# Will this change to a Trainium2 kernel pass its check?

The kernel runs 3 model parts in a row (lintf, moonenc, read2) on the 8 cores of one Trainium2 chip. It is written with Tile and Bass and kept as a source tree under src/, which a build step joins into one file. The check builds it, runs it in the instruction-level simulator with the race detector on, and compares the outputs with a reference. The source before the change passes.

## The change

~~~diff
--- a/src/lintf/layer.py
+++ b/src/lintf/layer.py
@@ -41,7 +41,7 @@
     with exchange.open_(k, 2, t.part[1]) as cc:
         send_tiles(k, cc, t.part[1], t.yq)
 def total(k, t):
-    return other.Total(k, t)
+    other.total(k, t)
 def keep_rows(k, t):
     rows = k.nc.dram_tensor("y0_mine", [96, 1024], BF)
     for y0, cols in zip(t.y0, (slice(0, FIRST), slice(FIRST, WIDTH))):
--- a/src/lintf/plan.py
+++ b/src/lintf/plan.py
@@ -22,7 +22,7 @@
         ("w_dn", "moon", 54912, (128, 4, 1024), BF),
         *((f"h2A{c}", "flip", 32768 + 3072 * c, (128, 8, 2, 96), BF) for c in range(4)),
         ("hidT", "table", 0, (128, 4, 6, 128), BF),
-        ("part0", "flip", 0, (96, 8, 416), BF), ("part1", "flip", 6656, (96, 8, 608), BF),
+        ("part0", "flip", 0, (96, 8, 416), BF), ("part1", "moon", 0, (96, 8, 608), BF),
         ("sT", "live", 0, (128, 6, 2, 256), BF),
         ("qkT", "live", 6144, (128, 3, 768), BF),
         *((f"yp{i}", "live", 2048 * i, (128, 416), BF) for i in range(6)),
@@ -34,7 +34,7 @@
         ("res", "live", 13856, (96, 1024), F32),
         *((f"h2T{c}", "mail", 384 * c, (128, 2, 96), BF) for c in range(4)),
         ("h2", "live", 19616, (96, 1024), BF),
-        ("y0_0", "flip", 16384, (96, 416), BF), ("y0_1", "flip", 17216, (96, 608), BF),
+        ("y0_0", "mail", 0, (96, 416), BF), ("y0_1", "moon", 9984, (96, 608), BF),
     ])
     t.x = [getattr(t, f"x{i}") for i in range(6)]
     t.w = [t.w_q, t.w_k, t.w_v]
--- a/src/lintf/rest.py
+++ b/src/lintf/rest.py
@@ -1,5 +1,5 @@
 from src.common.arena import PSUM
-from src.common.core import counts
+from src.common.core import counts, touch, whole
 from src.common.products import product
 from src.lintf import finish
 from src.lintf.config import FIRST, HALF, TILES
@@ -27,18 +27,15 @@
         done[(k.e3, self.count)] = [t.hidT, t.w_dn, *(t.yq[i] for i in sorted(tiles)), *(k.banks[b] for b in BANKS)]
         if self.x is not None:
             done[(k.e1, 1)] = [self.x, t.y0[0]]
-class Total:
-    def __init__(self, k, t):
-        self.k, self.t = k, t
-    def fill(self):
+def total(k, t):
+    done = {}
+    with k.tc.tile_critical(name="lintf_rest", done=done):
+        touch(k.nc.vector, t.y0[1])
         for h in range(2):
-            finish.total(self.k, self.t, 1, h, BANKS[h]).then_inc(self.k.e2, 1)
-    def after(self):
-        for h in range(2):
-            self.k.nc.vector.wait_ge(self.k.e2, h + 1)
-            finish.add(self.k, self.t, 1, h, BANKS[h]).then_inc(self.k.e3, 1)
-    def end(self, done):
-        k, t = self.k, self.t
-        counts(done, (k.e2, 2))
-        done[(k.e3, 2)] = [t.y0[1], t.part[1], t.res, k.const.ones, k.const.b_mdown, k.const.ident, *(k.banks[b] for b in BANKS)]
+            finish.total(k, t, 1, h, BANKS[h]).then_inc(k.mm, 1)
+            k.nc.vector.wait_ge(k.mm, h + 1)
+            finish.add(k, t, 1, h, BANKS[h]).then_inc(k.mm_d, 1)
+        counts(done, (k.mm, 2))
+        done[(k.mm_d, 2)] = [t.y0[1], t.part[1], t.res, k.const.ones, k.const.b_mdown, k.const.ident, *(k.banks[b] for b in BANKS)]
+        whole(done)
 
--- a/src/moonenc/norm.py
+++ b/src/moonenc/norm.py
@@ -25,8 +25,6 @@
         put.then_inc((k.flip_a, k.flip_d)[g], 1)
     if beside:
         beside.after()
-    else:
-        warm.inline(k, PSUM["idle"], 2)
 def ready(k, left_a, left_d):
     k.nc.tensor.wait_ge(k.flip_a, left_a + 1)
     k.nc.tensor.wait_ge(k.flip_d, left_d + 1)
--- a/src/read2/gate.py
+++ b/src/read2/gate.py
@@ -1,18 +1,22 @@
 from src.common.arena import PSUM
-from src.common import constants, flips
+from src.common import constants, flips, warm
 from src.common.core import Act, Alu, counts, touch, whole
 from src.common.products import product
 from src.read2 import roots
 from src.read2.config import HID, KT, rows_of
-def fold(k, t):
-    done, gain = {}, constants.column(k, "read2_g_m")
-    with k.tc.tile_critical(name="read_fold", done=done):
+class Fold:
+    def __init__(self, k, t):
+        self.k, self.t = k, t
+    def fill(self):
+        warm.inline(self.k, PSUM["idle"], 13)
+    def after(self):
+        k, t, gain = self.k, self.t, constants.column(self.k, "read2_g_m")
         for kk in range(KT):
             n, w = rows_of(kk), t.w_gu[:, kk].rearrange("p j n -> p (j n)")
-            put = k.nc.gpsimd.tensor_scalar(w[:n], w[:n], gain[:n, kk:kk + 1], None, op0=Alu.mult)
-        k.nc.gpsimd.memset(t.hf[:, KT - 1:, :], 0.0).then_inc(k.e0, 1)
-        done[(k.e0, 1)] = [t.w_gu, t.hf, k.const.cols]
-        whole(done)
+            put = k.nc.vector.tensor_scalar(w[:n], w[:n], gain[:n, kk:kk + 1], None, op0=Alu.mult)
+        put.then_inc(k.e3, 1)
+    def end(self, done):
+        done[(self.k.e3, 1)] = [self.t.w_gu, self.k.const.cols]
 def hidden(k, t):
     nc, ps = k.nc, k.banks[PSUM["read.gate"]]
     roots.squares(k, t, t.xA[:])
--- a/src/read2/layer.py
+++ b/src/read2/layer.py
@@ -2,7 +2,7 @@
 from src.common.core import BF
 from src.read2 import enter, gate, gather, merge, readout
 def fold(k, t):
-    gate.fold(k, t)
+    return gate.Fold(k, t)
 def clear(k, t):
     merge.clear(k, t)
 def enter_and_share(k, t, x):
--- a/src/read2/merge.py
+++ b/src/read2/merge.py
@@ -1,15 +1,16 @@
 from src.common.arena import PSUM
 from src.common import flips, softmax, warm
 from src.common.core import Alu, AX, counts, touch, whole
-from src.read2.config import WIDTH
+from src.read2.config import KT, WIDTH
 BANKS = PSUM["read.merge"]
 def clear(k, t):
     done = {}
     with k.tc.tile_critical(name="read_clear", done=done):
         for one in t.oA:
             k.nc.gpsimd.memset(one[:], 0.0)
+        k.nc.gpsimd.memset(t.hf[:, KT - 1:, :], 0.0)
         k.nc.gpsimd.memset(t.stA[:], 1.0).then_inc(k.e0, 1)
-        done[(k.e0, 1)] = [*t.oA, t.stA]
+        done[(k.e0, 1)] = [*t.oA, t.stA, t.hf]
         whole(done)
 def weights(k, t):
     nc = k.nc
--- a/src/schedule.py
+++ b/src/schedule.py
@@ -42,17 +42,17 @@
     moonenc.attend_and_share(k, mt, 0, 4)
     table.run(k, rt, 4)
     moonenc.finish(k, mt, 0, 0, lintf.rest(k, lt, 6))
-    lintf.share_rest(k, lt)
-    n = weights.run("load_table5", n, moonenc_plan.qkvo_loads(mt, ins, 1) + dn1 + tables[:2] + tables[5:], pace=4)
-    moonenc.enter_and_share(k, mt, 1, mt.x, lintf.total(k, lt))
-    y0 = lintf.keep_rows(k, lt)
+    n = weights.run("load_table5", n, moonenc_plan.qkvo_loads(mt, ins, 1) + dn1 + tables[:2], pace=4)
+    moonenc.enter_and_share(k, mt, 1, mt.x)
     table.run(k, rt, 0)
     moonenc.attend_and_share(k, mt, 1, 4)
     table.run(k, rt, 1)
-    moonenc.finish(k, mt, 1, 0)
-    n = weights.run("load_read", n, read2_plan.mlp_loads(rt, ins), pace=5)
-    read2.fold(k, rt)
+    n = weights.run("load_read", n, read2_plan.mlp_loads(rt, ins) + tables[5:], pace=5)
+    moonenc.finish(k, mt, 1, 0, read2.fold(k, rt))
+    lintf.share_rest(k, lt)
     read2.enter_and_share(k, rt, mt.x)
+    lintf.total(k, lt)
+    y0 = lintf.keep_rows(k, lt)
     read2.clear(k, rt)
     moonenc.round_rows(k, mt)
     read2.gate_and_share(k, rt)
~~~

## Review

The diff moves the lintf total, the second share, the read2 fold and several tiles (part1, y0_0, y0_1). This look is to find out how src/schedule.py orders the layers before the change, and which tile plans and loads stand around the moved lines.

~~~text
$ cat -n src/schedule.py | sed -n '1,80p'
1	from src.common import constants, core, norms, own, stream
2	from src.lintf import fold
3	from src.lintf import layer as lintf
4	from src.lintf import plan as lintf_plan
5	from src.moonenc import layer as moonenc
6	from src.moonenc import plan as moonenc_plan
7	from src.read2 import layer as read2
8	from src.read2 import plan as read2_plan
9	from src.read2 import table
10	def run(tc, ins, outs):
11	    k = core.Core(tc)
12	    k.const, k.norm, k.own = constants.place(k), norms.place(k), own.place(k)
13	    lt, mt, rt = lintf_plan.place(k), moonenc_plan.place(k), read2_plan.place(k)
14	    with tc.manual_schedule():
15	        program(k, lt, mt, rt, ins, outs)
16	    k.close()
17	def program(k, lt, mt, rt, ins, outs):
18	    weights = stream.Stream(k)
19	    tables = read2_plan.table_loads(rt, ins)
20	    n = weights.run("load_first", 0, lintf_plan.first_loads(lt, ins), queues=lintf_plan.FIRST_QUEUES)
21	    norms.prepare(k)
22	    constants.prepare(k)
23	    fold.selectors(k, lt)
24	    own.prepare(k)
25	    small = constants.late_loads(k.const, ins) + moonenc_plan.angle_loads(mt, ins)
26	    n = weights.run("load_lintf", n, lintf_plan.later_loads(lt, ins) + moonenc_plan.qkvo_loads(mt, ins, 0) + small)
27	    lintf.attend_and_share(k, lt)
28	    constants.turn_late(k)
29	    lintf.fold_up(k, lt, 5)
30	    lintf.project_and_share(k, lt)
31	    moonenc.heads(k, mt)
32	    moonenc.tables(k, mt)
33	    (up0, dn0), (up1, dn1) = (moonenc_plan.mlp_loads(mt, ins, l) for l in range(2))
34	    n = weights.run("load_moon0", n, up0 + dn0 + tables[2:3], pace=1)
35	    lintf.expand_and_share(k, lt, 10)
36	    table.run(k, rt, 2)
37	    lintf.finish(k, lt)
38	    n = weights.run("load_table3", n, tables[3:5], pace=2)
39	    moonenc.enter_and_share(k, mt, 0, lt.y0[0], lintf.rest(k, lt, 0, mt.x))
40	    table.run(k, rt, 3)
41	    n = weights.run("load_moon1", n, up1, pace=3)
42	    moonenc.attend_and_share(k, mt, 0, 4)
43	    table.run(k, rt, 4)
44	    moonenc.finish(k, mt, 0, 0, lintf.rest(k, lt, 6))
45	    lintf.share_rest(k, lt)
46	    n = weights.run("load_table5", n, moonenc_plan.qkvo_loads(mt, ins, 1) + dn1 + tables[:2] + tables[5:], pace=4)
47	    moonenc.enter_and_share(k, mt, 1, mt.x, lintf.total(k, lt))
48	    y0 = lintf.keep_rows(k, lt)
49	    table.run(k, rt, 0)
50	    moonenc.attend_and_share(k, mt, 1, 4)
51	    table.run(k, rt, 1)
52	    moonenc.finish(k, mt, 1, 0)
53	    n = weights.run("load_read", n, read2_plan.mlp_loads(rt, ins), pace=5)
54	    read2.fold(k, rt)
55	    read2.enter_and_share(k, rt, mt.x)
56	    read2.clear(k, rt)
57	    moonenc.round_rows(k, mt)
58	    read2.gate_and_share(k, rt)
59	    table.run(k, rt, 5)
60	    read2.sum_and_share(k, rt)
61	    halves = [(y0[:, 512 * c:512 * c + 512], outs[0][:, 512 * c:512 * c + 512]) for c in range(2)]
62	    read2.read_and_share(k, rt, halves, (mt.y1[:], outs[1]), 7)
63	    read2.finish(k, rt, outs[2], 30)
~~~

The order in src/schedule.py was shown: the old program shares the rest at line 45, totals inside enter_and_share at line 47 and folds at line 54 after moonenc.finish of layer 1. This look is to find which offsets and regions the tiles of src/lintf/plan.py take.

~~~text
$ cat -n src/lintf/plan.py | sed -n '1,75p'
1	from src.common.core import BF, F32
2	def place(k):
3	    t = k.arena.place_all("lintf", [
4	        *((f"x{i}", "table", 2048 * i, (128, 1024), BF) for i in range(6)),
5	        ("xT", "table", 12288, (128, 8, 768), BF),
6	        *((f"w_{n}", "table", 24576 + 2048 * j, (128, 8, 128), BF) for j, n in enumerate("qkv")),
7	        ("high", "table", 30720, (6, 384), BF),
8	        ("pairs", "table", 31488, (6, 384), BF),
9	        ("rows", "table", 32256, (6, 6, 128), BF),
10	        ("six", "table", 33792, (128, 6, 6), BF),
11	        ("b6", "table", 33888, (128, 8, 6), BF),
12	        ("sel", "table", 34016, (128, 12), BF), ("low", "table", 34048, (6, 1), F32), ("one", "table", 34080, (128, 1), F32),
13	        ("e", "table", 39936, (128, 3, 256), F32),
14	        ("w_g", "table", 43008, (128, 8, 3, 128), BF),
15	        ("qk", "table", 33792 + 320, (128, 3, 384), BF),
16	        ("g_row", "table", 36864, (1, 1024), BF), ("b_row", "table", 50688, (1, 1024), BF), ("b_qkv", "table", 52736, (1, 384), BF),
17	        ("state", "table", 53504, (128, 2, 65), BF),
18	        ("g_cols", "const", 1440, (128, 8), F32),
19	        ("w_o", "flip", 0, (128, 8, 1024), BF),
20	        ("w_up", "flip", 16384, (128, 8, 512), BF),
21	        ("b_up", "flip", 54272, (128, 4), F32),
22	        ("w_dn", "moon", 54912, (128, 4, 1024), BF),
23	        *((f"h2A{c}", "flip", 32768 + 3072 * c, (128, 8, 2, 96), BF) for c in range(4)),
24	        ("hidT", "table", 0, (128, 4, 6, 128), BF),
25	        ("part0", "flip", 0, (96, 8, 416), BF), ("part1", "flip", 6656, (96, 8, 608), BF),
26	        ("sT", "live", 0, (128, 6, 2, 256), BF),
27	        ("qkT", "live", 6144, (128, 3, 768), BF),
28	        *((f"yp{i}", "live", 2048 * i, (128, 416), BF) for i in range(6)),
29	        *((f"yq{i}", "table", 46080 + 1216 * i, (128, 608), BF) for i in range(6)),
30	        ("va", "flip", 51200, (128, 6, 2, 65), BF),
31	        ("mix", "live", 13856, (128, 6, 128), BF),
32	        ("mixT", "mail", 0, (128, 8, 6, 16), BF),
33	        ("mixA", "mail", 1856, (128, 8, 96), BF),
34	        ("res", "live", 13856, (96, 1024), F32),
35	        *((f"h2T{c}", "mail", 384 * c, (128, 2, 96), BF) for c in range(4)),
36	        ("h2", "live", 19616, (96, 1024), BF),
37	        ("y0_0", "flip", 16384, (96, 416), BF), ("y0_1", "flip", 17216, (96, 608), BF),
38	    ])
39	    t.x = [getattr(t, f"x{i}") for i in range(6)]
40	    t.w = [t.w_q, t.w_k, t.w_v]
41	    t.y0 = [t.y0_0, t.y0_1]
42	    t.h2A, t.h2T = [t.h2A0, t.h2A1, t.h2A2, t.h2A3], [t.h2T0, t.h2T1, t.h2T2, t.h2T3]
43	    t.yp, t.yq = ([getattr(t, f"{name}{i}") for i in range(6)] for name in ("yp", "yq"))
44	    t.part = [t.part0, t.part1]
45	    return t
46	def first_loads(t, ins):
47	    rows = [(t.g_row, t.g_row[:], ins["lintf_g_a"].rearrange("(o n) -> o n", o=1)), (t.b_row, t.b_row[:], ins["lintf_b_a"].rearrange("(o n) -> o n", o=1))]
48	    x = [(t.x[i], t.x[i][:], ins["lintf_x"][128 * i:128 * i + 128, :]) for i in range(6)]
49	    w = [(t.w[j], t.w[j][:], ins["lintf_w_" + n].rearrange("(p k) n -> p k n", p=128)) for j, n in enumerate("qkv")]
50	    own = [(t.b_qkv, t.b_qkv[:, 128 * j:128 * j + 128], ins["lintf_b_" + n].rearrange("(o n) -> o n", o=1)) for j, n in enumerate("qkv")]
51	    return [*rows, w[0], w[1], w[2], x[1], x[0], *own, *x[2:]]
52	FIRST_QUEUES = (0, 1, 0, 1, 0, 1) + 8 * (0,)
53	def later_loads(t, ins):
54	    loads = []
55	    for w, n, order, parts in ((t.w_o, "w_o", "(k p)", 4), (t.w_up, "w_mup", "(p k)", 2), (t.w_dn, "w_mdown", "(k p)", 2)):
56	        src = ins["lintf_" + n].rearrange(f"{order} n -> p k n", p=128)
57	        step = src.shape[1] // parts
58	        loads += [(w, w[:, c * step:(c + 1) * step, :], src[:, c * step:(c + 1) * step, :]) for c in range(parts)]
59	    return loads
~~~

The tiles of src/lintf/plan.py are named against regions such as flip, moon, mail, live and table. This look is to find where the table loads and the read2 tiles lie in src/read2/plan.py.

~~~text
$ cat -n src/read2/plan.py | sed -n '1,80p'
1	from src.common.core import BF, F32
2	from src.read2.config import GROUP, GROUPS, PAIRS
3	def place(k):
4	    t = k.arena.place_all("read", [
5	        *((f"tab{q}", "table", 9216 * q, (128, 8, 576), BF) for q in range(PAIRS)),
6	        *((f"wide{q}", "flip", 9216 * q, (128, 4, 1024), BF) for q in range(PAIRS)),
7	        *((f"last{q}", "flip", 9216 * q + 8192, (128, 512), BF) for q in range(PAIRS)),
8	        ("P", "moon", 0, (128, 3, 512), BF),
9	        ("PT", "moon", 3072, (128, 3, 4, 128), BF),
10	        ("acc", "moon", 6144, (128, 576), F32),
11	        ("o", "mail", 0, (128, 576), BF),
12	        ("st", "mail", 1152, (128, 2), F32),
13	        ("diag", "moon", 9600, (128, 8, 128), BF),
14	        ("w_gu", "moon", 16640, (128, 5, 2, 192), BF),
15	        ("w_dn", "moon", 20480, (96, 2, 640), BF),
16	        ("x2", "moon", 23040, (16, 640), BF),
17	        ("sg", "moon", 24320, (128, 192), F32),
18	        ("hid", "moon", 25088, (128, 192), BF),
19	        ("hidT", "moon", 25472, (96, 2, 128), BF),
20	        ("xT", "mail", 1664, (128, 5, 16), BF),
21	        ("xA", "mail", 1856, (128, 8, 5, 16), BF),
22	        ("xK", "moon", 27424, (128, 5, 128), BF),
23	        ("sq", "moon", 28704, (128, 5, 128), BF),
24	        ("yT", "mail", 0, (128, 8, 5, 16), BF),
25	        ("yA", "moon", 31264, (128, 8, 5, 16), BF),
26	        ("z", "moon", 32544, (128, 5, 16), F32),
27	        ("zT", "mail", 1664, (128, 5, 16), BF),
28	        ("hA", "mail", 1856, (128, 8, 5, 16), BF),
29	        ("hf", "moon", 34304, (128, 6, 128), BF),
30	        ("mx", "moon", 35840, (128, GROUPS), F32),
31	        ("sums", "moon", 35904, (128, GROUPS), F32),
32	        ("neg", "moon", 35968, (128, 4), F32),
33	        ("alpha", "moon", 36000, (128, 4), F32),
34	        ("wt", "moon", 36128, (128, 8), F32),
35	        ("all", "moon", 36160, (128, 8), F32),
36	        ("tiny", "moon", 36192, (128, 4), F32),
37	        ("ms", "moon", 36224, (128, 1), F32),
38	        ("rstd", "moon", 36256, (128, 1), F32),
39	        *((f"oA{g}", "moon", 41600 + 2304 * g, (128, 2, 576), BF) for g in range(4)),
40	        ("stA", "moon", 50816, (128, 8, 2), F32),
41	        ("res", "mail", 0, (128, 576), BF),
42	    ])
43	    t.oA = [getattr(t, f"oA{g}") for g in range(4)]
44	    for name in ("tab", "wide", "last"):
45	        setattr(t, name, [getattr(t, f"{name}{q}") for q in range(PAIRS)])
46	    return t
47	def mlp_loads(t, ins):
48	    out = []
49	    for j, n in enumerate(("w_gate", "w_up")):
50	        src = ins["read2_" + n]
51	        out.append((t.w_gu, t.w_gu[:, :4, j, :], src[:512].rearrange("(k p) n -> p k n", p=128)))
52	        out.append((t.w_gu, t.w_gu[:64, 4, j, :], src[512:]))
53	    src = ins["read2_w_down"].rearrange("(k p) n -> p k n", p=96)
54	    return out + [(t.w_dn, t.w_dn[:, :, :576], src), (t.w_dn, t.w_dn[:, :, 576:], src[:, :, 512:])]
55	def table_loads(t, ins):
56	    rows = 2 * GROUP
57	    return [(t.tab[q], t.tab[q][:], ins["read2_table"][rows * q:rows * q + rows].rearrange("(p b) n -> p b n", p=128)) for q in range(PAIRS)]
~~~

The change puts the new part1 at moon 0 and y0_1 at moon 9984. This look is to find the placements of the moon and live tiles and the load lists in src/moonenc/plan.py.

~~~text
$ cat -n src/moonenc/plan.py | sed -n '1,70p'
1	from src.common.core import BF, F32
2	from src.moonenc.config import KP
3	def place(k):
4	    rows = [(f"w_{n}{l}", "moon", 3328 * j, (KP, 4, 416), BF) for j, n in enumerate("qkv") for l in range(2)]
5	    rows += [(f"w_o{l}", "moon", 9984, (52, 8, 416), BF) for l in range(2)]
6	    for l in range(2):
7	        at = 16640 + 24960 * l
8	        rows += [
9	            (f"w_up{l}", "moon", at, (KP + 1, 4, 1664), BF),
10	            (f"w_dn{l}", "moon", at + 13312, (128, 13, 416), BF),
11	            (f"b_dn{l}", "moon", at + 24128, (1, 416), BF),
12	        ]
13	    return k.arena.place_all("moon", rows + [
14	        ("pT", "live", 0, (128, 4608), BF),
15	        ("turn", "live", 0, (96, 4, 8, 16, 2), F32),
16	        ("out", "live", 4096, (52, 8, 3, 96), BF),
17	        ("vB", "live", 4608, (52, 768), BF),
18	        ("gT", "live", 0, (128, 13, 96), BF),
19	        ("got", "live", 17952, (128, 8, 3, 96), BF),
20	        ("kB", "flip", 51200, (128, 768), BF),
21	        ("qB", "flip", 52736, (128, 768), BF),
22	        ("V", "flip", 54304, (128, 6, 53), BF),
23	        ("mix", "live", 9216, (128, 6, 52), BF),
24	        ("mixT", "live", 9856, (52, 8, 96), BF),
25	        ("hd_k", "live", 9216, (96, 8, 52), BF),
26	        ("hd_q", "live", 10048, (96, 8, 52), BF),
27	        ("mixA", "live", 11392, (52, 8, 96), BF),
28	        ("h", "live", 12928, (96, 416), BF),
29	        ("hT", "live", 24896, (128, 4, 96), BF),
30	        ("x", "live", 22848, (96, 416), F32),
31	        ("nm", "live", 24512, (128, 6), BF),
32	        ("inv", "live", 24544, (128, 6), F32),
33	        ("tab", "live", 24576, (96, 2, 16, 2), F32),
34	        ("raw", "live", 22848, (128, 6, 2, 16), BF),
35	        ("y1", "live", 12928, (96, 416), BF),
36	    ])
37	def weight(t, name, l):
38	    return getattr(t, f"{name}{l}")
39	def qkvo_loads(t, ins, l):
40	    out = []
41	    for n in "kqv":
42	        w = weight(t, f"w_{n}", l)
43	        out.append((w, w[:], ins[f"moonenc_w_{n}"][l].rearrange("(p k) n -> p k n", p=KP)))
44	    w = weight(t, "w_o", l)
45	    return out + [(w, w[:], ins["moonenc_w_o"][l].rearrange("(h e) n -> e h n", h=8))]
46	def mlp_loads(t, ins, l):
47	    up, dn, bd = (weight(t, n, l) for n in ("w_up", "w_dn", "b_dn"))
48	    return [
49	        (up, up[:KP], ins["moonenc_w_up"][l].rearrange("(p k) n -> p k n", p=KP)),
50	        (up, up[KP:, 3, :], ins["moonenc_b_up"][l].rearrange("(o n) -> o n", o=1)),
51	    ], [
52	        (dn, dn[:], ins["moonenc_w_down"][l].rearrange("(k p) n -> p k n", p=128)),
53	        (bd, bd[:], ins["moonenc_b_down"][l].rearrange("(o n) -> o n", o=1)),
54	    ]
55	def angle_loads(t, ins):
56	    return [(t.raw, t.raw[:, :, j, :], ins[n].rearrange("(i p) n -> p i n", p=128)) for j, n in enumerate(("moonenc_cos", "moonenc_sin"))]
~~~

The schedule moves both share_rest and total past the second moonenc.finish. This look is to find what src/lintf/layer.py sends, and which tiles its shares use.

~~~text
$ cat -n src/lintf/layer.py | sed -n '1,70p'
1	from src.common import exchange, warm
2	from src.common.core import BF, whole
3	from src.lintf import attend, fold, mlp, outproj
4	from src.lintf import finish as last
5	from src.lintf import rest as other
6	from src.lintf.config import FIRST, WIDTH
7	def attend_and_share(k, t):
8	    attend.run(k, t)
9	    with exchange.open_(k, 1, t.mixA) as cc:
10	        gain = exchange.scatter(cc, 0, t.mixA[:], t.mixT[:].rearrange("p s i a -> p s (i a)"), "R p S t -> S p R t")
11	        exchange.arrived(cc, 0, gain, t.mixA)
12	def fold_up(k, t, idle):
13	    done = {}
14	    with k.tc.tile_critical(name="lintf_fold", done=done):
15	        warm.inline(k, 3, idle)
16	        fold.up(k, t)
17	        fold.up_uses(k, t, done)
18	        whole(done)
19	def project_and_share(k, t):
20	    with exchange.open_(k, 5, *t.h2A) as cc:
21	        outproj.run(k, t)
22	        gains = {c: exchange.gather(cc, c, t.h2A[c][:], t.h2T[c][:], "R p k t -> S p R k t", sent=4) for c in mlp.ORDER}
23	        for c in mlp.ORDER:
24	            exchange.arrived(cc, c, gains[c], t.h2A[c])
25	        exchange.left(k, cc, 4, 4, *t.h2T)
26	def expand_and_share(k, t, idle):
27	    with exchange.open_(k, 2, t.part[0]) as cc:
28	        mlp.run(k, t, idle)
29	        send_tiles(k, cc, t.part[0], t.yp)
30	def send_tiles(k, cc, part, tiles):
31	    gain = 0
32	    for i, rows in enumerate(tiles):
33	        gain += exchange.scatter(cc, 0, part[16 * i:16 * i + 16], rows[:], "R (S a) n -> S a R n", sent=1)
34	    exchange.arrived(cc, 0, gain, part)
35	    exchange.left(k, cc, 1, len(tiles), *tiles)
36	def finish(k, t):
37	    last.first(k, t)
38	def rest(k, t, first, x=None):
39	    return other.Groups(k, t, first, x)
40	def share_rest(k, t):
41	    with exchange.open_(k, 2, t.part[1]) as cc:
42	        send_tiles(k, cc, t.part[1], t.yq)
43	def total(k, t):
44	    return other.Total(k, t)
45	def keep_rows(k, t):
46	    rows = k.nc.dram_tensor("y0_mine", [96, 1024], BF)
47	    for y0, cols in zip(t.y0, (slice(0, FIRST), slice(FIRST, WIDTH))):
48	        k.nc.sync.dma_start(out=rows[:, cols], in_=y0[:])
49	    return rows
~~~

The lines place read2 tab5 at table 46080 to 55296 and the lintf yq tiles at table 46080 plus 1216 times i; the changed schedule loads tab5 before share_rest sends yq. This look is to find how src/common/stream.py issues and paces a load.

~~~text
$ cat -n src/common/stream.py | sed -n '1,60p'
1	from src.common.core import whole
2	RING = 16
3	class Stream:
4	    def __init__(self, k):
5	        self.k = k
6	        self.ring = [k.tc.alloc_semaphore(f"load{r}") for r in range(RING)]
7	    def run(self, name, first, loads, pace=0, queues=(0,)):
8	        k, done = self.k, {}
9	        with k.tc.tile_critical(name=name, done=done):
10	            if pace:
11	                k.nc.sync.wait_ge(k.pace, pace)
12	            for n, (tensor, dst, src) in enumerate(loads):
13	                slot, turn = (first + n) % RING, n // RING
14	                queue = (k.nc.sync, k.nc.scalar)[queues[n % len(queues)]]
15	                if turn:
16	                    queue.wait_ge(self.ring[slot], 16 * turn)
17	                queue.dma_start(out=dst, in_=src).then_inc(self.ring[slot], 16)
18	                done[(self.ring[slot], 16 * turn + 16)] = [tensor]
19	            whole(done)
20	        return first + len(loads)
~~~

Line 42 of src/lintf/layer.py sends yq inside exchange.open_ with part1 named as the receiver. This look is to find what src/common/exchange.py waits for before a remote write and how it releases the sent tiles.

~~~text
$ cat -n src/common/exchange.py | sed -n '1,80p'
1	from concourse import mybir
2	from concourse.replica_groups import get_cc_xor_peer_info
3	CORES = [list(range(8))]
4	BITS = mybir.dt.uint16
5	def open_(k, sems, *buffers):
6	    return k.tc.collective(replica_groups=CORES, shared_outs=[b[:] for b in buffers], sems=sems)
7	def gather(cc, n, into, source, pattern, sent=None):
8	    return cc.remote_dma_broadcast_einops(into, source, remote_sem=cc.sems[n], repeat=pattern, local_sem=cc.sems[sent] if sent else None)
9	def scatter(cc, n, into, source, pattern, sent=None):
10	    return cc.remote_dma_broadcast_einops(into, source, remote_sem=cc.sems[n], rearrange=pattern, local_sem=cc.sems[sent] if sent else None)
11	def to_first(k, cc, *sends):
12	    peers = {}
13	    for arm in k.tc.SwitchCoreId([mybir.EngineType.Pool]):
14	        rank = arm.logical % 8
15	        for r in range(8):
16	            peers[r] = get_cc_xor_peer_info(arm.logical - rank + r, r, node_id_4=arm.node_id_4)
17	        mine = peers[rank]
18	        for sems, buffers, source in sends:
19	            group = 8 // len(buffers)
20	            cc.remote_dma(buffers[rank // group][:, rank % group].bitcast(BITS), source[:].bitcast(BITS), remote_sem=cc.sems[sems[rank // group]],
21	                          pid=mine.peer_pid, routing_id=mine.peer_routing_id, dma_engine_mask=mine.peer_dma_mask)
22	        if rank == 0:
23	            for sems, buffers, _ in sends:
24	                group = 8 // len(buffers)
25	                for g, (n, buffer) in enumerate(zip(sems, buffers)):
26	                    gain = sum(peers[r].peer_dma_mask.bit_count() for r in range(group * g, group * g + group))
27	                    cc.wait_inc(cc.sems[n], gain, acquire=[buffer[:]])
28	def arrived(cc, n, gain, *buffers):
29	    cc.wait_inc(cc.sems[n], gain, acquire=[b[:] for b in buffers])
30	def left(k, cc, n, sends, *sources):
31	    cc.wait_inc(cc.sems[n], sends * k.nc.gpsimd.remote_dma_broadcast_local_sem_inc, acquire_for_writing=[s[:] for s in sources],
32	                block_collective=True)
33	def release(cc, n, *buffers):
34	    return cc.remote_sem_update_broadcast(cc.sems[n], release=[b[:] for b in buffers]).ins.remote_sem_inc()
35	def credited(cc, n, gain):
36	    cc.wait_inc(cc.sems[n], gain, block_collective=True)
37	def rows_in_pieces(k, cc, first, slot, pieces, other, room):
38	    views = [view(slot, source) for source, _ in pieces]
39	    arrived(cc, first, gather(cc, first, views[0], pieces[0][0], "R p n -> S R p n"), slot)
40	    beside = view(room, other[0])
41	    arrived(cc, first + 1, gather(cc, first + 1, beside, other[0], "R p n -> S R p n"), room)
42	    store_rows(k, views[0], pieces[0][1])
43	    credit = release(cc, first + 2, slot)
44	    store_rows(k, beside, other[1])
45	    credited(cc, first + 2, credit)
46	    arrived(cc, first + 3, gather(cc, first + 3, views[1], pieces[1][0], "R p n -> S R p n"), slot)
47	    store_rows(k, views[1], pieces[1][1])
48	def view(slot, source):
49	    rows, width = source.shape
50	    return slot.rearrange("r n -> (r n)")[:8 * rows * width].rearrange("(r p n) -> r p n", r=8, p=rows)
51	def store_rows(k, every, out):
52	    rows = out.rearrange("(i r a) n -> i r a n", i=6, r=8)
53	    for i in range(6):
54	        k.nc.sync.dma_start(out=rows[i], in_=every[:, 16 * i:16 * i + 16, :])
~~~

The libraries hold the rules for memory dependences, and docs/ describes Tile; neither has been shown on overlap yet. This look is to find which pages and lines of docs/ speak of tensors that share bytes, of overlap or of unwritten reads.

~~~text
$ grep -rnE 'overlap|uninit|unwritten|another tensor|aliase?s?\b|same bytes|clobber' docs
(library or docs, not printed)
~~~

The grep in docs/ pointed to docs/trainium-docs/programming-models/02-tile.md, lines 154 to 180, on aliases at shared bytes and on handshakes. This look is to find what Tile orders for such aliases.

~~~text
$ cat -n docs/trainium-docs/programming-models/02-tile.md | sed -n '140,190p'
(library or docs, not printed)
~~~

Line 154 of docs/trainium-docs/programming-models/02-tile.md says which tensors count as aliases. This look is to find where lib/concourse handles bytes lost to an overlapping buffer.

~~~text
$ grep -rnE 'check_uninitialized_reads|overlap.kill|[Uu]ninitialized (read|memory)|reads? (of )?uninitialized|is_initialized|mark_init|InvalidRead|killed' lib/concourse
(library or docs, not printed)
~~~

This look is to find how lib/concourse/bass_interp_rust.pyi, pointed to at lines 453 and 919, describes reads of initialised bytes and overlapping buffers.

~~~text
$ grep -rnE 'initiali|overlap|alias|another|kill|stale|unwritten' lib/concourse/bass_interp_rust.pyi
(library or docs, not printed)
~~~

Whether the second share or total has a conflict of its own still depends on what read2.enter_and_share touches in mail and moon. This look is to find which tiles src/read2/enter.py reads and writes between share_rest and total.

~~~text
$ cat -n src/read2/enter.py | sed -n '1,60p'
1	from src.common.arena import PSUM
2	from src.common import flips
3	from src.common.core import Act, counts, touch, whole
4	from src.read2.config import KT, LAST, OWN, WIDTH
5	def run(k, t, x):
6	    nc, done, c, b = k.nc, {}, k.const, k.banks
7	    with k.tc.tile_critical(name="read_enter", done=done):
8	        nc.scalar.preload_act_table(Act.Silu)
9	        touch(nc.scalar, t.x2)
10	        touch(nc.vector, t.x2, t.xT)
11	        nc.vector.tensor_copy(t.x2[:, :416], x[:OWN, :]).then_inc(k.e0, 1)
12	        nc.scalar.copy(t.x2[:, 416:WIDTH], x[:OWN, :160])
13	        nc.scalar.copy(t.x2[:, WIDTH:], x[:OWN, 96:160]).then_inc(k.e1, 1)
14	        nc.tensor.wait_ge(k.e0, 1)
15	        nc.tensor.wait_ge(k.e1, 1)
16	        flips.flip(k, PSUM["read.enter"], [t.x2[:, 128 * n:128 * n + 128] for n in range(KT)], OWN).then_inc(k.flip, 1)
17	        nc.vector.wait_ge(k.flip, 1)
18	        flips.copy_out(nc.vector, t.xT[:].rearrange("p k a -> p (k a)"), k.half(PSUM["read.enter"])[:, :KT * OWN]).then_inc(k.flip_d, 1)
19	        counts(done, (k.e0, 1), (k.e1, 1), (k.flip, 1))
20	        done[(k.flip_d, 1)] = [t.xT, t.x2, x, c.ident, b[0]]
21	        whole(done)
22	assert WIDTH - 512 == LAST
~~~

Line 462 of lib/concourse/bass_interp_rust.pyi says that a read of another tensor's bytes raises by default, and src/read2/enter.py touches x2, xT and x, away from part1 and yq. Does the changed kernel stop at the read of yq by share_rest, after tab5 was loaded over it?

## Verdict

1. The change moves lintf.share_rest behind the second moonenc.finish and puts tables[5:] into load_read, ahead of it.
2. src/lintf/plan.py line 29 places yq at table 46080 + 1216*i, ending at 46080 + 6*1216 = 53376. src/read2/plan.py line 5 places tab5 at 9216*5 = 46080, 9216 bytes long. tab5 covers all six yq tiles.
3. Before, share_rest (src/schedule.py line 45) read yq ahead of load_table5 (line 46), and left() in src/common/exchange.py held later writes until the sends had gone.
4. Now load_read comes first. The load likely waits for the writes of yq, and the later send likely waits for the load. That would give no race, but yq is lost when the send reads it.
5. The simulator stub (lines 453 to 465) says that such a read raises by default.
6. Other hazards: y0_0 at mail 0 ends at 832, below xT at 1664, which read2.enter writes. The res tile, live 13856 to 17952, lies between h and got. part1 at moon 0 ends at 9728, inside the q, k, v weights; this stays open.
7. The fold's e3 count of one matches its one increment; total's use of mm in its own section is listed.
8. The lost yq weighs most.

Forecast: bad read.

## The check

~~~text
tile_stack_lintf_moonenc_read2.py: 48 modules, 2018 lines
E   concourse.bass_interp.WorkerFailure: Worker process crashed during simulation: 1 (exit code 1), 2 (exit code 1), 4 (exit code 1), 5 (exit code 1), 6 (exit code 1), 7 (exit code 1), 8 (exit code 1)
E   Worker 1 raised RuntimeError: Attempt to read data for sbuf tensor timed_kernel/lintf_yq0_154 (id: 67) accessed memory that's potentially conflicting with
E     - timed_kernel/read_tab5_213 (debug: Some(OpDebugInfo(OpDebugInfoData { op_name: None, tensorizer_id: None, filename: Some("tile_stack_lintf_moonenc_read2.py"), lineno: Some(51), bass_funcname: Some("common_arena__Arena.place"), kernel_name: Some("test_tile_stack_lintf_moonenc_read2:timed_kernel"), 
E    [len(self.mem_ids) = 175]
E   caused by RuntimeError: in instruction I-2929: OpDebugInfo(OpDebugInfoData { op_name: None, tensorizer_id: None, filename: Some("tile_stack_lintf_moonenc_read2.py"), lineno: Some(384), bass_funcname: Some("common_exchange__scatter"), kernel_name: Some("test_tile_stack_lintf_moonenc_read2:timed_kernel"), 
E   (The other workers' errors are in this exception's `raised`, and on stderr.)
1 failed
~~~

## Finding the cause

The run stopped at the read of lintf_yq0 in exchange.scatter, with read_tab5 as the conflicting writer, as forecast. This look is to find whether src/moonenc/enter.py runs without a beside object, since both layers had one before the change.

~~~text
$ cat -n src/moonenc/enter.py | sed -n '1,80p'
1	from src.common.arena import PSUM
2	from src.common import flips, norms
3	from src.common.core import Alu, counts, touch, whole
4	from src.common.products import product
5	from src.moonenc import norm
6	from src.moonenc.config import HEAD, HEADS, KP, KT, OWN, TURN, WIDTH
7	from src.moonenc.plan import weight
8	BANKS, V_BANKS, FLIP_BANKS = PSUM["moon.k_q"], PSUM["moon.v"], PSUM["moon.heads"]
9	def project(k, t, l, n):
10	    w = weight(t, ("w_k", "w_q")[n], l)
11	    steps = [(t.hT[:KP, kk, :], w[:, kk, :]) for kk in range(KT)]
12	    product(k, k.banks[BANKS[n]][:OWN, :WIDTH], steps).then_inc(k.mm, 1)
13	def values(k, t, l, g):
14	    w = weight(t, "w_v", l)
15	    for j in range(4):
16	        at = HEAD * (4 * g + j)
17	        steps = [(w[:, kk, at:at + HEAD], t.hT[:KP, kk, :]) for kk in range(KT)]
18	        put = product(k, k.banks[V_BANKS[g]][:HEAD, OWN * j:OWN * j + OWN], steps)
19	    put.then_inc(k.val, 1)
20	def keep_values(k, t, g):
21	    k.nc.scalar.wait_ge(k.val, g + 1)
22	    src = k.banks[V_BANKS[g]][:HEAD, :4 * OWN].rearrange("p (h t) -> p h t", h=4)
23	    k.nc.scalar.copy(t.out[:, 4 * g:4 * g + 4, 2, :], src).then_inc(k.val_a, 1)
24	def turn(k, t, n):
25	    nc, z = k.nc, k.banks[BANKS[n]][:OWN, :WIDTH].rearrange("p (h e) -> p h e", h=HEADS)[:, :, :TURN]
26	    hd, shape = (t.hd_k, t.hd_q)[n], [OWN, HEADS, TURN]
27	    by = [t.turn[:, 2 * n + j].rearrange("p h d e -> p h (d e)") for j in range(2)]
28	    nc.vector.wait_ge(k.mm, 1 + n)
29	    for j in range(2):
30	        table = t.tab[:, j:j + 1].rearrange("p o d e -> p o (d e)").to_broadcast(shape)
31	        put = nc.vector.tensor_tensor(by[j], z, table, op=Alu.mult)
32	    put.then_inc(k.low, 1)
33	    nc.vector.drain()
34	    cos, sin = t.turn[:, 2 * n], t.turn[:, 2 * n + 1]
35	    out = hd[:, :, :TURN].rearrange("p h (d e) -> p h d e", e=2)
36	    nc.vector.tensor_tensor(out[:, :, :, 0], cos[:, :, :, 0], sin[:, :, :, 1], op=Alu.subtract)
37	    nc.vector.tensor_tensor(out[:, :, :, 1], cos[:, :, :, 1], sin[:, :, :, 0], op=Alu.add).then_inc(k.top, 1)
38	def rest(k, t, n):
39	    z = k.banks[BANKS[n]][:OWN, :WIDTH].rearrange("p (h e) -> p h e", h=HEADS)
40	    k.nc.scalar.wait_ge(k.low, n + 1)
41	    k.nc.scalar.copy((t.hd_k, t.hd_q)[n][:, :, TURN:], z[:, :, TURN:]).then_inc(k.exp, 1)
42	def flip(k, t, n):
43	    hd = (t.hd_k, t.hd_q)[n]
44	    k.nc.tensor.wait_ge(k.top, n + 1)
45	    k.nc.tensor.wait_ge(k.exp, n + 1)
46	    flips.flip(k, FLIP_BANKS[n], [hd[:, h, :] for h in range(HEADS)], OWN).then_inc(k.flip, 1)
47	def keep(k, t, n):
48	    engine, event = ((k.nc.scalar, k.flip_a), (k.nc.vector, k.flip_d))[n]
49	    engine.wait_ge(k.flip, 3 + n)
50	    src = k.half(FLIP_BANKS[n])[:HEAD, :HEADS * OWN].rearrange("p (h t) -> p h t", h=HEADS)
51	    flips.copy_out(engine, t.out[:, :, n, :], src).then_inc(event, 1)
52	def run(k, t, l, rows, beside=None):
53	    done, c, b = {}, k.const, k.banks
54	    with k.tc.tile_critical(name=f"moon_enter{l}", done=done):
55	        touch(k.nc.vector, t.h, t.hT, t.turn, t.hd_k, t.out)
56	        touch(k.nc.scalar, t.hT, t.hd_k, t.out)
57	        touch(k.nc.gpsimd, k.norm.root)
58	        norm.run(k, t, rows[:, :WIDTH], "moonenc_g_a", l, 0, 0, 0, 12, beside)
59	        norm.ready(k, 0, 0)
60	        project(k, t, l, 0)
61	        project(k, t, l, 1)
62	        values(k, t, l, 0)
63	        turn(k, t, 0)
64	        rest(k, t, 0)
65	        flip(k, t, 0)
66	        values(k, t, l, 1)
67	        turn(k, t, 1)
68	        keep_values(k, t, 0)
69	        keep(k, t, 0)
70	        rest(k, t, 1)
71	        flip(k, t, 1)
72	        keep_values(k, t, 1)
73	        keep(k, t, 1)
74	        more = norms.finish(k, done, 1)
75	        counts(done, (k.flip, 4), (k.flip_a, 2), (k.mm, 2), (k.low, 2), (k.top, 2), (k.exp, 2), (k.val, 2))
76	        done[(k.val_a, 2)] = [t.out, b[3], b[5], b[7]]
77	        done[(k.flip_d, 2)] = [
78	            t.out, rows, t.h, t.hd_k, t.hd_q, t.hT, t.tab, t.turn, weight(t, "w_k", l), weight(t, "w_q", l), weight(t, "w_v", l), c.ident, c.late_f, *b, *more,
79	        ]
80	        if beside:
~~~

Before the change, load_read waits for pace 5 in src/schedule.py. This look is to find at which place src/moonenc/outproj.py raises pace and on which engine.

~~~text
$ cat -n src/moonenc/outproj.py | sed -n '1,30p'
1	from src.common.arena import PSUM
2	from src.common.core import Alu
3	from src.common.products import product
4	from src.moonenc.config import HEADS, OWN, WIDTH
5	from src.moonenc.plan import weight
6	def run(k, t, l):
7	    nc, w = k.nc, weight(t, "w_o", l)
8	    product(k, k.banks[PSUM["moon.project"]][:OWN, :WIDTH], [(t.mixA[:, h, :], w[:, h, :]) for h in range(HEADS)]).then_inc(k.mm, 1)
9	    nc.tensor.nop().then_inc(k.pace, 1)
10	    nc.vector.wait_ge(k.mm, 1)
11	    nc.vector.tensor_tensor(t.x[:], k.banks[PSUM["moon.project"]][:OWN, :WIDTH], t.x[:], op=Alu.add).then_inc(k.mm_d, 1)
12	    nc.vector.drain()
~~~

Before the change, src/schedule.py runs table 5 at line 59. This look is to find which engines src/read2/table.py uses and what it writes over flip when table 5 is run.

~~~text
$ cat -n src/read2/table.py | sed -n '1,45p'
1	from src.common.arena import PSUM
2	from src.common.core import counts, whole
3	def flip(k, t, q, b, base):
4	    if b >= 4:
5	        k.nc.tensor.wait_ge((k.flip_a, k.flip_d)[b % 2], b // 2 - 1)
6	    bank = k.half(base + b % 4)
7	    for kk in range(4):
8	        put = k.nc.tensor.transpose(bank[:, 128 * kk:128 * kk + 128], t.tab[q][:, b, 128 * kk:128 * kk + 128], k.const.ident[:])
9	    put.then_inc(k.flip, 1)
10	def keep(k, t, q, b, base):
11	    engine, event = ((k.nc.scalar, k.flip_a), (k.nc.vector, k.flip_d))[b % 2]
12	    engine.wait_ge(k.flip, b + 1)
13	    src = k.half(base + b % 4)[:, :512].rearrange("p (k v) -> p k v", k=4)
14	    (engine.tensor_copy if b % 2 else engine.copy)(t.wide[q][:, :, 128 * b:128 * b + 128], src).then_inc(event, 1)
15	def last(k, t, q, base):
16	    nc, bank = k.nc, k.half(base)
17	    nc.tensor.wait_ge(k.flip_a, 3)
18	    for b in range(4):
19	        for g in range(2):
20	            put = nc.tensor.transpose(bank[64 * g:64 * g + 64, 128 * b:128 * b + 128], t.tab[q][:, 4 * g + b, 512:], k.const.ident[:])
21	    put.then_inc(k.flip, 1)
22	    nc.scalar.wait_ge(k.flip, 9)
23	    nc.scalar.copy(t.last[q][:], bank[:, :512]).then_inc(k.flip_a, 1)
24	def run(k, t, q):
25	    done, b, base = {}, k.banks, PSUM["table"][0]
26	    with k.tc.tile_critical(name=f"table{q}", done=done):
27	        for n in range(8):
28	            flip(k, t, q, n, base)
29	            keep(k, t, q, n, base)
30	        last(k, t, q, base)
31	        counts(done, (k.flip, 9))
32	        done[(k.flip_a, 5)] = [t.tab[q], k.const.ident, t.wide[q], t.last[q], *b[base:base + 4]]
33	        done[(k.flip_d, 4)] = [t.wide[q], b[base + 1], b[base + 3]]
34	        whole(done)
~~~

The change puts part1 at moon 0, where other cores write by remote DMA, and src/common/exchange.py opens the block through tc.collective. This look is to find where lib/concourse/tile.py describes its handshake and the shared outputs.

~~~text
$ grep -rnE 'shared_outs|def collective|block_collective|acquire_for_writing' lib/concourse/tile.py
(library or docs, not printed)
~~~

Line 58 of src/moonenc/enter.py hands 12 and beside to norm.run, and src/read2/table.py reads tab5 through run, with no pace. Does loading tab5 behind share_rest let each yq tile be read before its bytes change owner?

Worker 1 reports that lintf_yq0 was read in common_exchange__scatter from bytes last written through read_tab5. src/lintf/plan.py line 29 places the yq tiles at table 46080 to 53376, and src/read2/plan.py line 5 places tab5 at table 46080 to 55296. The Groups objects in both lintf.rest uses write yq; share_rest sends it. The change put tables[5:] into load_read, which stands ahead of the second moonenc.finish, and moved share_rest behind that finish. So the load of tab5 came first and the send found its bytes. The line that set it off is the load_read line of src/schedule.py with tables[5:], standing ahead of the moved share_rest. table.run(k, rt, 5) needs tab5 only after gate_and_share.

~~~diff
--- a/src/schedule.py
+++ b/src/schedule.py
@@ -47,9 +47,10 @@
     table.run(k, rt, 0)
     moonenc.attend_and_share(k, mt, 1, 4)
     table.run(k, rt, 1)
-    n = weights.run("load_read", n, read2_plan.mlp_loads(rt, ins) + tables[5:], pace=5)
+    n = weights.run("load_read", n, read2_plan.mlp_loads(rt, ins), pace=5)
     moonenc.finish(k, mt, 1, 0, read2.fold(k, rt))
     lintf.share_rest(k, lt)
+    n = weights.run("load_last", n, tables[5:])
     read2.enter_and_share(k, rt, mt.x)
     lintf.total(k, lt)
     y0 = lintf.keep_rows(k, lt)
~~~

The check likely passes: tab5 is loaded after the yq sends, for which the load waits through left, and it is ready before table.run(k, rt, 5). The main remaining risk is the new place of part1, which other cores write into the bytes of the layer 1 weights.

~~~text
tile_stack_lintf_moonenc_read2.py: 48 modules, 2019 lines
Relative error of output 0 in the simulator: 2.978e-03
Relative error of output 1 in the simulator: 3.474e-03
Relative error of output 2 in the simulator: 1.018e-02
1 passed
~~~

The fix was run again with one part left out at a time (lines of the changed kernel):
- src/schedule.py:50: needed; without it: E   concourse.bass_interp.WorkerFailure: Worker process crashed during simulation: 3 (exit code 1), 4 (exit code 1), 6 (exit code 1), 7 (exit code 1)
- src/schedule.py:53: needed; without it: E   concourse.bass_interp.WorkerFailure: Worker process crashed during simulation: 1 (exit code 1), 2 (exit code 1), 3 (exit code 1), 4 (exit code 1), 5 (exit code 1), 6 (exit code 1), 7 (exit code 1)

## Why

In src/lintf/plan.py the six yq tiles start at table 46080 and end at 53376; in src/read2/plan.py tab5 starts at table 46080 and takes 9216 bytes, so it covers them all. The change put tables[5:] into load_read and moved lintf.share_rest, which sends yq, behind that load and the second moonenc.finish. The run stopped in common_exchange__scatter: the message names read_tab5 as conflicting with the read of lintf_yq0. With tab5 loaded in load_last, behind share_rest, the kernel passed. Leaving out either part of that patch made it crash again, though those two printed results name no tensor.

Here the source before the change and the version that passed had share_rest ahead of the tab5 load in src/schedule.py, while the version that failed at yq0 had it behind.

Read before the verdict: src/schedule.py:1-80, src/lintf/plan.py:1-75, src/read2/plan.py:1-80, src/moonenc/plan.py:1-70, src/lintf/layer.py:1-70, src/common/stream.py:1-60, src/common/exchange.py:1-80, docs/trainium-docs/programming-models/02-tile.md:140-190, src/read2/enter.py:1-60.
